# Will this change to a Trainium2 kernel pass its check?

The kernel runs 3 model parts in a row (pe, gru, lumina) on the 8 cores of one Trainium2 chip. It is written with Tile and Bass and kept as a source tree under src/, which a build step joins into one file. The check builds it, runs it in the instruction-level simulator with the race detector on, and compares the outputs with a reference. The source before the change passes.

## The change

~~~diff
--- a/src/common/softmax.py
+++ b/src/common/softmax.py
@@ -18,7 +18,7 @@
     ring.written[u] = k.pe.mark(inst)
     k.dve.after(k.pe, ring.written[u])
     ring.read[u] = (k.dve, k.dve.mark(nc.vector.reduce_max(out=out, in_=ps[:, 0:n], axis=AXIS.X)))
-def max_rows(k, m, mark, count, ring, q_row):
+def max_rows(k, m, mark, count, ring, q_row, copier):
     nc = k.nc
     u, bank = ring.take(k)
     ps = k.sb.bank(bank)[64:65, 0 : count * P]
@@ -26,8 +26,9 @@
     for i in range(count):
         inst = nc.tensor.matmul(ps[:, i * P : (i + 1) * P], lhsT=m[:, i : i + 1], rhs=k.sb.k_minus[:, :], start=True, stop=True)
     ring.written[u] = k.pe.mark(inst)
-    k.dve.after(k.pe, ring.written[u])
-    ring.read[u] = (k.dve, k.dve.mark(nc.vector.tensor_copy(q_row, ps)))
+    copier.after(k.pe, ring.written[u])
+    copy = nc.scalar.copy if copier is k.act else nc.vector.tensor_copy
+    ring.read[u] = (copier, copier.mark(copy(q_row, ps)))
     return ring.read[u][1]
 def score_unit(k, ring, q, keys, n, scale, probs, probs_free):
     nc = k.nc
--- a/src/lumina/attention.py
+++ b/src/lumina/attention.py
@@ -17,10 +17,10 @@
     warm(k, BANK_SPARE, 6)
     ring = softmax.Pass((BANK_ROWS,))
     for h in range(HEADS):
-        rows[h] = softmax.max_rows(k, sb.l_m2[:, 2 * h : 2 * h + 2], maxima[h], TILES, ring, sb.l_qa[64:65, h])
+        rows[h] = softmax.max_rows(k, sb.l_m2[:, 2 * h : 2 * h + 2], maxima[h], TILES, ring, sb.l_qa[64:65, h], k.act)
     for h in range(HEADS):
         ps = sb.bank(BANKS_SCORE[h])
-        k.pe.after(k.dve, rows[h])
+        k.pe.after(k.act, rows[h])
         for t in range(TILES):
             inst = nc.tensor.matmul(ps[:, t * TOKENS : (t + 1) * TOKENS], lhsT=sb.l_ka[:, h, t * P : (t + 1) * P], rhs=sb.l_qa[:, h], start=True, stop=True)
         k.act.after(k.pe, k.pe.mark(inst))
--- a/src/pe/attention.py
+++ b/src/pe/attention.py
@@ -22,7 +22,7 @@
         m = sb.pe_m1[:, h, 0:tiles]
         k.dve.after(*s.max_ring.read[s.max_ring.count - 1])
         mark = k.dve.mark(nc.vector.reduce_max(out=m, in_=sb.pe_m2[:, h, 0:tiles], axis=AXIS.X))
-        s.rows[job] = softmax.max_rows(k, m, mark, tiles, s.max_ring, sb.pe_qa[64:65, h, t0 : t0 + n])
+        s.rows[job] = softmax.max_rows(k, m, mark, tiles, s.max_ring, sb.pe_qa[64:65, h, t0 : t0 + n], k.dve)
     return [lambda t=t, i=i: unit(t, i) for i in range(2) for t in range(tiles)] + [finish]
 def units_of(job):
     tiles = 512 // CHUNKS[job[0]][3]
~~~

## Review

The change moves the row copy of each head in lumina from the vector engine to the scalar engine. What do the lines of src/common/softmax.py show about the ring, the marks and the waits around max_rows?

~~~text
$ cat -n src/common/softmax.py | sed -n '1,70p'
1	from src.common.names import ACT, AXIS, P
2	class Pass:
3	    def __init__(self, banks):
4	        self.banks, self.count, self.written, self.read = banks, 0, {}, {}
5	    def take(self, k):
6	        u = self.count
7	        self.count += 1
8	        if u >= len(self.banks):
9	            k.pe.after(*self.read[u - len(self.banks)])
10	        return u, self.banks[u % len(self.banks)]
11	def max_unit(k, ring, q, keys, k0, n, out):
12	    nc = k.nc
13	    u, bank = ring.take(k)
14	    ps = k.sb.bank(bank, 2)
15	    for at in range(0, n, 512):
16	        m = min(512, n - at)
17	        inst = nc.tensor.matmul(ps[:, at : at + m], lhsT=q, rhs=keys[:, k0 + at : k0 + at + m], start=True, stop=True)
18	    ring.written[u] = k.pe.mark(inst)
19	    k.dve.after(k.pe, ring.written[u])
20	    ring.read[u] = (k.dve, k.dve.mark(nc.vector.reduce_max(out=out, in_=ps[:, 0:n], axis=AXIS.X)))
21	def max_rows(k, m, mark, count, ring, q_row):
22	    nc = k.nc
23	    u, bank = ring.take(k)
24	    ps = k.sb.bank(bank)[64:65, 0 : count * P]
25	    k.pe.after(k.dve, mark)
26	    for i in range(count):
27	        inst = nc.tensor.matmul(ps[:, i * P : (i + 1) * P], lhsT=m[:, i : i + 1], rhs=k.sb.k_minus[:, :], start=True, stop=True)
28	    ring.written[u] = k.pe.mark(inst)
29	    k.dve.after(k.pe, ring.written[u])
30	    ring.read[u] = (k.dve, k.dve.mark(nc.vector.tensor_copy(q_row, ps)))
31	    return ring.read[u][1]
32	def score_unit(k, ring, q, keys, n, scale, probs, probs_free):
33	    nc = k.nc
34	    u, bank = ring.take(k)
35	    ps = k.sb.bank(bank)[:, 0 : len(keys) * n].rearrange("p (t n) -> p t n", n=n)
36	    for t, tile in enumerate(keys):
37	        inst = nc.tensor.matmul(ps[:, t], lhsT=tile, rhs=q, start=True, stop=True)
38	    ring.written[u] = k.pe.mark(inst)
39	    k.act.after(k.pe, ring.written[u])
40	    k.act.after(*probs_free)
41	    ring.read[u] = (k.act, k.act.mark(nc.scalar.activation(out=probs, in_=ps, func=ACT.Exp, scale=scale)))
42	    return ring.read[u][1]
43	def value_unit(k, out, values, probs, probs_mark, first, last):
44	    k.pe.after(k.act, probs_mark)
45	    return k.pe.mark(k.nc.tensor.matmul(out, lhsT=values, rhs=probs, start=first, stop=last))
46	def halves(odd):
47	    return (slice(64, 128), slice(0, 64)) if odd else (slice(0, 64), slice(64, 128))
48	def log(k, out, sums):
49	    return k.nc.scalar.activation(out=out, in_=sums, func=ACT.Ln)
50	def inverse(k, out, logs):
51	    return k.nc.scalar.activation(out=out, in_=logs, func=ACT.Exp, scale=-1.0)
~~~

The ring hands PE the engine and mark stored in ring.read, and max_rows returns only the mark, so every caller must pair it with the right engine. What does src/lumina/attention.py show of the other readers and writers of l_qa, BANK_ROWS and the scalar engine's order?

~~~text
$ cat -n src/lumina/attention.py | sed -n '1,80p'
1	from src.common import banks, softmax
2	from src.common.names import ACT, AXIS, P
3	from src.common.warm import warm
4	from src.lumina.config import HEADS, SCALE, TILES, TOKENS
5	BANKS_MAX, BANK_ROWS, BANKS_SCORE, BANKS_OUT, BANK_SPARE = (banks.of(n) for n in ("l_max", "l_row", "l_score", "l_out", "warm_att"))
6	def run(k, turns, v):
7	    nc, sb = k.nc, k.sb
8	    maxima, rows, probs, done = {}, {}, {}, {}
9	    k.pe.after(k.dve, turns[2].done)
10	    k.pe.after(k.act, v)
11	    for h in range(HEADS):
12	        ps = sb.bank(BANKS_MAX[h])
13	        for t in range(TILES):
14	            inst = nc.tensor.matmul(ps[:, t * TOKENS : (t + 1) * TOKENS], lhsT=sb.l_qa[:, h, t * P : (t + 1) * P], rhs=sb.l_ka[:, h], start=True, stop=True)
15	        k.dve.after(k.pe, k.pe.mark(inst))
16	        maxima[h] = k.dve.mark(nc.vector.reduce_max(out=sb.l_m2[:, 2 * h : 2 * h + 2], in_=ps.rearrange("p (t n) -> p t n", t=TILES), axis=AXIS.X))
17	    warm(k, BANK_SPARE, 6)
18	    ring = softmax.Pass((BANK_ROWS,))
19	    for h in range(HEADS):
20	        rows[h] = softmax.max_rows(k, sb.l_m2[:, 2 * h : 2 * h + 2], maxima[h], TILES, ring, sb.l_qa[64:65, h])
21	    for h in range(HEADS):
22	        ps = sb.bank(BANKS_SCORE[h])
23	        k.pe.after(k.dve, rows[h])
24	        for t in range(TILES):
25	            inst = nc.tensor.matmul(ps[:, t * TOKENS : (t + 1) * TOKENS], lhsT=sb.l_ka[:, h, t * P : (t + 1) * P], rhs=sb.l_qa[:, h], start=True, stop=True)
26	        k.act.after(k.pe, k.pe.mark(inst))
27	        probs[h] = k.act.mark(nc.scalar.activation(out=sb.l_PT[:, h].rearrange("p t n -> p (t n)"), in_=ps, func=ACT.Exp, scale=SCALE))
28	    for h in range(HEADS):
29	        k.pe.after(k.dve, maxima[h])
30	        for t in range(TILES):
31	            done[h] = softmax.value_unit(k, sb.bank(BANKS_OUT[h])[:, 0:TOKENS], sb.l_va[:, t, h], sb.l_PT[:, h, t], probs[h], t == 0, t == TILES - 1)
32	    warm(k, BANK_SPARE, 8)
33	    mixed = {}
34	    for group in ((0, 1), (2,)):
35	        slot = group[0] // 2
36	        for h in group:
37	            mine, sums = softmax.halves(h == 1)
38	            k.act.after(k.pe, done[h])
39	            inst = softmax.log(k, sb.l_lnr[mine, slot], sb.bank(BANKS_OUT[h])[sums, 0:TOKENS])
40	        k.act.chain(inst)
41	        rows = slice(0, 64 * len(group))
42	        k.dve.after(k.act, k.act.mark(softmax.inverse(k, sb.l_rl[rows, slot], sb.l_lnr[rows, slot])))
43	        for h in group:
44	            mine = softmax.halves(h == 1)[0]
45	            k.dve.after(k.pe, done[h])
46	            mixed[h] = k.dve.mark(nc.vector.tensor_mul(sb.l_mix[mine, h // 2], sb.bank(BANKS_OUT[h])[mine, 0:TOKENS], sb.l_rl[mine, slot]))
47	    return mixed
~~~

Where over the whole of src/ do l_qa, BANK_ROWS, max_rows, l_m2 and BANKS_SCORE appear, and does any other caller of max_rows exist?

~~~text
$ grep -rnE 'l_qa|BANK_ROWS|max_rows|l_m2|BANKS_SCORE|BANK_SPARE' src
src/pe/first.py:16:    angles = rope.Tables(sb.pe_angx, project.BANK_SPARE)
src/pe/first.py:27:            norm.turn(k, n, t - 2, banks.of("tile"), project.BANK_SPARE, IDLE.get(t, 0))
src/pe/first.py:52:        project.turn(k, p, 2, CHUNKS[2], angles.copied, 0, project.BANK_SPARE)
src/pe/layer.py:33:    k.cols = vectors.turn(k, loads.late, project.BANK_SPARE)
src/pe/layer.py:40:    warm(k, attention.BANKS_SCORE[1], 12)
src/pe/project.py:4:BANK_Q, BANK_K, BANKS_TURN, BANK_V, BANK_SPARE = (banks.of(n) for n in ("q", "k", "pair", "v", "spare"))
src/pe/attention.py:5:BANKS_MAX, BANKS_SCORE, BANKS_OUT = banks.of("max")[::2], banks.of("score"), banks.of("out")
src/pe/attention.py:11:        self.max_ring, self.score_ring = softmax.Pass(BANKS_MAX), softmax.Pass(BANKS_SCORE)
src/pe/attention.py:25:        s.rows[job] = softmax.max_rows(k, m, mark, tiles, s.max_ring, sb.pe_qa[64:65, h, t0 : t0 + n])
src/gru/steps.py:6:BANKS_A, BANKS_B, BANK_SPARE = banks.of("gate_a"), banks.of("gate_b"), banks.of("warm_gru")
src/gru/steps.py:90:            warm(k, BANK_SPARE, 9)
src/common/softmax.py:21:def max_rows(k, m, mark, count, ring, q_row):
src/lumina/output.py:6:BANKS, BANKS_SUM, BANKS_NORM, BANK_SPARE = (banks.of(n) for n in ("part", "sum", "l_norm", "warm_wo2"))
src/lumina/output.py:26:    warm(k, BANK_SPARE, 5)
src/lumina/output.py:40:        sb.k_eps[:, 1:2], BANKS_NORM, sb.l_h2[:, :, :], sb.l_g2[:, :], mod.vector(k, SHIFT_M, 0, KC), lambda i: warm(k, BANK_SPARE, (4, 8)[i]), gather,
src/lumina/layer.py:4:BANK_SPARE = banks.of("warm_in")
src/lumina/layer.py:18:    warm(k, BANK_SPARE, 8)
src/lumina/project.py:9:        ("lumina_gq", [(low, sb.l_qa[0:64, 0]), (high, sb.l_qa[0:64, 1])]),
src/lumina/project.py:11:        ("lumina_gqk", [(low, sb.l_qa[0:64, 2]), (high, sb.l_ka[0:64, 2])]),
src/lumina/plan.py:40:    ("l_qa", V0 + 30720, (P, 3, 256), BF, "l_in", "l_att"),
src/lumina/plan.py:46:    ("l_m2", V0 + 42496, (P, 6), BF, "l_att", "l_att"),
src/lumina/enter.py:57:    nc.vector.memset(sb.l_qa[64:128, :, :], 0.0)
src/lumina/attention.py:5:BANKS_MAX, BANK_ROWS, BANKS_SCORE, BANKS_OUT, BANK_SPARE = (banks.of(n) for n in ("l_max", "l_row", "l_score", "l_out", "warm_att"))
src/lumina/attention.py:14:            inst = nc.tensor.matmul(ps[:, t * TOKENS : (t + 1) * TOKENS], lhsT=sb.l_qa[:, h, t * P : (t + 1) * P], rhs=sb.l_ka[:, h], start=True, stop=True)
src/lumina/attention.py:16:        maxima[h] = k.dve.mark(nc.vector.reduce_max(out=sb.l_m2[:, 2 * h : 2 * h + 2], in_=ps.rearrange("p (t n) -> p t n", t=TILES), axis=AXIS.X))
src/lumina/attention.py:17:    warm(k, BANK_SPARE, 6)
src/lumina/attention.py:18:    ring = softmax.Pass((BANK_ROWS,))
src/lumina/attention.py:20:        rows[h] = softmax.max_rows(k, sb.l_m2[:, 2 * h : 2 * h + 2], maxima[h], TILES, ring, sb.l_qa[64:65, h])
src/lumina/attention.py:22:        ps = sb.bank(BANKS_SCORE[h])
src/lumina/attention.py:25:            inst = nc.tensor.matmul(ps[:, t * TOKENS : (t + 1) * TOKENS], lhsT=sb.l_ka[:, h, t * P : (t + 1) * P], rhs=sb.l_qa[:, h], start=True, stop=True)
src/lumina/attention.py:32:    warm(k, BANK_SPARE, 8)
~~~

The grep over src/ shows two callers of max_rows, both in the diff; l_qa lives from l_in to l_att and is memset in lumina/enter.py line 57. Open hazards: bank sharing of BANK_ROWS and BANKS_SCORE, the l_qa memset order, and act mark counts. Only the names l_max, l_row, l_score, l_out and warm_att are known so far for the banks of lumina attention; the numbers decide which PSUM banks coincide. What entries does src/common/banks.py hold, if the table lies there?

~~~text
$ cat -n src/common/banks.py | sed -n '1,60p'
1	from src.common.stages import STAGES
2	ROWS = (
3	    ("tile", (0, 1), "start", "qkv", ()),
4	    ("q", (2,), "start", "qkv", ()),
5	    ("k", (3,), "start", "qkv", ()),
6	    ("pair", (4, 5), "start", "qkv", ()),
7	    ("v", (6,), "start", "qkv", ()),
8	    ("spare", (7,), "start", "qkv", ()),
9	    ("max", (0, 1, 2, 3), "qkv", "att", ("tile", "q", "k")),
10	    ("score", (4, 5), "att", "att", ()),
11	    ("out", (6, 7), "att", "att", ()),
12	    ("own", (2, 3), "wo", "wo", ()),
13	    ("wo", (0, 1, 2, 3), "wo", "wo", ("own",)),
14	    ("norm", (4, 5), "wo", "wo", ()),
15	    ("mod", (7,), "wo", "up", ()),
16	    ("warm_wo", (6,), "wo", "wo", ()),
17	    ("up", (0, 1, 2, 3, 6, 7, 4, 5), "up", "up", ("mod",)),
18	    ("down", (0, 1, 2, 3), "down", "down", ()),
19	    ("rows0", (4, 7), "gru_out", "gru_out", ()),
20	    ("gate_a", (0, 1), "gru", "gru", ()),
21	    ("gate_b", (2, 3), "gru", "gru", ()),
22	    ("state", (5, 6), "down", "gru", ()),
23	    ("warm_gru", (7,), "gru", "gru", ()),
24	    ("rows1_late", (0, 1), "gru_out", "gru_out", ()),
25	    ("turn_x", (5,), "gru_out", "l_in", ()),
26	    ("turn_n", (6, 0), "gru_out", "l_in", ("rows1_late",)),
27	    ("angles", (7,), "l_in", "l_in", ()),
28	    ("warm_in", (2,), "l_in", "l_in", ()),
29	    ("pack", (0, 1, 2), "l_qkv", "l_qkv", ()),
30	    ("mean", (3, 4, 5), "l_qkv", "l_qkv", ()),
31	    ("l_v", (6, 7), "l_qkv", "l_qkv", ()),
32	    ("l_score", (0, 1, 2), "l_att", "l_att", ()),
33	    ("l_max", (3, 4, 5), "l_att", "l_att", ()),
34	    ("l_out", (3, 4, 5), "l_att", "l_att", ("l_max",)),
35	    ("l_row", (6,), "l_att", "l_att", ()),
36	    ("warm_att", (7,), "l_att", "l_att", ()),
37	    ("part", (0, 1, 2, 6), "l_wo", "l_wo", ()),
38	    ("sum", (7, 0), "l_wo", "l_wo", ("part",)),
39	    ("l_norm", (3, 4), "l_wo", "l_wo", ()),
40	    ("rows1_early", (3, 4), "l_wo", "l_wo", ("l_norm",)),
41	    ("warm_wo2", (5,), "l_wo", "l_wo", ()),
42	    ("gate", (0, 2), "l_ff", "l_ff", ()),
43	    ("gated", (1, 6), "l_ff", "l_ff", ()),
44	    ("part2", (3, 4, 5, 7), "l_down", "l_down", ()),
45	    ("sum2", (0, 6), "l_down", "l_down", ()),
46	    ("rows2", (1, 2), "l_down", "l_down", ()),
47	)
48	def checked(rows):
49	    stage, table = STAGES.index, {}
50	    for i, (name, banks, first, last, _) in enumerate(rows):
51	        for other, others, a, b, _ in rows[:i]:
52	            meet = stage(first) <= stage(b) and stage(a) <= stage(last) and set(banks) & set(others)
53	            assert not meet or other in rows[i][4], (other, name)
54	        table[name] = banks
55	    return table
56	TABLE = checked(ROWS)
57	def of(name):
58	    banks = TABLE[name]
59	    return banks[0] if len(banks) == 1 else banks
~~~

Line 57 of src/lumina/enter.py clears rows 64 to 127 of l_qa with the vector engine, and the row copy now comes from the scalar engine. What order do the lines of this file set between that memset and later engines?

~~~text
$ cat -n src/lumina/enter.py | sed -n '1,75p'
1	from src.common import banks, consts, norm, rope
2	from src.common.lines import Batch
3	from src.common.names import ALU, P
4	from src.lumina import load, mod
5	from src.lumina.config import EPS, ORDER, SHIFT_A, XC
6	BANK_X, BANKS_N, BANK_ANGLES = banks.of("turn_x"), banks.of("turn_n"), banks.of("angles")
7	NALL = ("nalla", "nallb")
8	def turn(k, rows, mark, bank, out, copier):
9	    chunks = out.shape[1]
10	    ps = k.sb.bank_bf(bank)[:, 0 : chunks * 32]
11	    k.pe.after(*mark)
12	    for c in range(chunks):
13	        inst = k.nc.tensor.transpose(ps[:, c * 32 : (c + 1) * 32], rows[:, c * P : (c + 1) * P], k.sb.k_ident[0:32, 0:32])
14	    copier.after(k.pe, k.pe.mark(inst))
15	    copy = k.nc.scalar.copy if copier is k.act else k.nc.vector.tensor_copy
16	    return copier.mark(copy(out.rearrange("p c t -> p (c t)"), ps))
17	def norm_and_send(k, g, rows_marks):
18	    nc, sb = k.nc, k.sb
19	    y = sb.g_y1[0:32, 1]
20	    rows_mark = rows_marks[1]
21	    for i, cols in enumerate((slice(0, 512), slice(512, 768))):
22	        k.dve.after(k.act, rows_marks[i])
23	        inst = nc.vector.bn_stats(sb.v_st[0:32, 0, i], y[:, cols])
24	    k.dve.chain(inst)
25	    stats = k.dve.mark(nc.vector.bn_aggr(sb.v_mv[0:32, 0], sb.v_st[0:32, 0].rearrange("p a b -> p (a b)")))
26	    rs = sb.v_rs[0:32, 0:1]
27	    k.pool.after(k.dve, stats)
28	    k.pool.chain(nc.gpsimd.tensor_scalar_add(rs, sb.v_mv[0:32, 0, 1:2], EPS))
29	    root = k.pool.mark(consts.inverse_root(k, rs, 1, 32))
30	    k.dve.after(k.pool, root)
31	    k.dve.after(k.dve, stats)
32	    marks, parts = [], ((slice(0, 384), slice(0, 3)), (slice(384, 768), slice(3, 6)))
33	    for cols, _ in parts:
34	        n, x = sb.l_n[0:32, cols], y[:, cols]
35	        marks.append(k.dve.mark(nc.vector.tensor_scalar(out=n, in0=x, scalar1=sb.v_mv[0:32, 0, 0:1], scalar2=rs, op0=ALU.subtract, op1=ALU.mult)))
36	    k.pe.after(k.act, g.heads[6])
37	    k.pe.after(k.dve, g.tails[6])
38	    x = turn(k, y, (k.act, rows_mark), BANK_X, sb.l_xT[:, :, :], k.act)
39	    for i, (cols, chunks) in enumerate(parts):
40	        copier = (k.act, k.dve)[i]
41	        k.pool.after(copier, turn(k, sb.l_n[0:32, cols], (k.dve, marks[i]), BANKS_N[i], sb.l_nT[:, chunks], copier))
42	        k.x.gather(NALL[i], sb.l_nall[:, :, chunks].rearrange("p r c t -> p r (c t)"), sb.l_nT[:, chunks].rearrange("p c t -> p (c t)"), (k.pool, "mod"))
43	    return x
44	def load_angles(k):
45	    batch = Batch(k.tc, "l_angles")
46	    k.pool.after(k.pe, k.down_done)
47	    load.angles(k, batch)
48	    return batch
49	def tables(k, batch):
50	    sb = k.sb
51	    batch.done(k.pool)
52	    angles = rope.Tables(sb.l_angx, BANK_ANGLES)
53	    angles.add(k, [(sb.l_angn[:, i], out[:, :].rearrange("p (c s b) -> p s c b", s=2, b=16)) for i, out in enumerate((sb.l_cosT, sb.l_sinT))])
54	    return angles.copied
55	def blank(k):
56	    nc, sb = k.nc, k.sb
57	    nc.vector.memset(sb.l_qa[64:128, :, :], 0.0)
58	    nc.vector.memset(sb.l_ka[64:128, :, :], 1.0)
59	    return k.dve.mark(nc.vector.memset(sb.l_va[:, :, :, :], 1.0))
60	def spread(k, gains):
61	    sb, marks = k.sb, []
62	    k.act.after(k.dve, gains)
63	    k.dve.after(k.dve, gains)
64	    for i, c in enumerate(ORDER):
65	        dst = sb.l_hT[:, c].rearrange("p (r t) -> p r t", t=32)
66	        line = (k.dve, k.act, k.dve)[i % 3]
67	        k.x.arrived(line, NALL[i // XC])
68	        marks.append((line, norm.affine(k, line, dst, sb.l_nall[:, :, c % XC], sb.l_g1[:, c : c + 1], mod.vector(k, SHIFT_A, c))))
69	    return marks
~~~

The earlier grep shows src/lumina/project.py naming rows 0 to 63 of l_qa and l_ka. What writes them here, and which mark is v that PE awaits in attention line 10?

~~~text
$ cat -n src/lumina/project.py | sed -n '1,75p'
1	from src.common import banks, norm, rope, vectors
2	from src.common.names import ACT, ALU, P
3	from src.lumina.config import KC, ORDER, TILES, TOKENS
4	BANKS, BANKS_MEAN, BANKS_V = banks.of("pack"), banks.of("mean"), banks.of("l_v")
5	LOADS = (("l_qkv0",), ("l_qkv1",), ("l_qkv2", "l_qkv3"))
6	def packs(sb):
7	    low, high = slice(0, 64), slice(64, 128)
8	    return (
9	        ("lumina_gq", [(low, sb.l_qa[0:64, 0]), (high, sb.l_qa[0:64, 1])]),
10	        ("lumina_gk", [(low, sb.l_ka[0:64, 0]), (high, sb.l_ka[0:64, 1])]),
11	        ("lumina_gqk", [(low, sb.l_qa[0:64, 2]), (high, sb.l_ka[0:64, 2])]),
12	    )
13	def product(k, i, h):
14	    nc, sb = k.nc, k.sb
15	    ps = sb.bank(BANKS[i])[:, 0:TOKENS]
16	    for key in LOADS[i]:
17	        k.stream.wait(k.pe, key)
18	    for j, c in enumerate(ORDER):
19	        k.pe.after(*h[j])
20	        inst = nc.tensor.matmul(ps, lhsT=sb.l_w_qkv[:, c, i * P : (i + 1) * P], rhs=sb.l_hT[:, c], start=(j == 0), stop=(j == KC - 1))
21	    raw = k.pe.mark(inst)
22	    k.act.after(k.pe, raw)
23	    return raw, k.act.mark(nc.scalar.activation(out=sb.l_sq[:, i], in_=ps, func=ACT.Square))
24	def head_norm(k, i, raw, square, gain):
25	    nc, sb = k.nc, k.sb
26	    ms = sb.bank(BANKS_MEAN[i])[:, 0:TOKENS]
27	    k.pe.after(k.act, square)
28	    mean = k.pe.mark(nc.tensor.matmul(ms, lhsT=sb.k_head[:, :], rhs=sb.l_sq[:, i], start=True, stop=True))
29	    m = norm.root(k, BANKS_MEAN[i], TOKENS, mean, 1, sb.k_eps[:, 1:2], sb.l_ln[:, i], sb.l_rs[:, i])
30	    k.dve.after(k.pe, raw)
31	    k.dve.after(k.act, m)
32	    return k.dve.mark(nc.vector.scalar_tensor_tensor(out=sb.l_qg[:, i], in0=sb.bank(BANKS[i])[:, 0:TOKENS], scalar=vectors.col(k, gain), in1=sb.l_rs[:, i], op0=ALU.mult, op1=ALU.mult))
33	def values(k, t, h):
34	    nc, sb = k.nc, k.sb
35	    ps = sb.bank(BANKS_V[t])[:, 0:192]
36	    k.stream.wait(k.pe, "l_qkv4")
37	    for c in range(KC):
38	        inst = nc.tensor.matmul(ps, lhsT=sb.l_hT[:, c, t * P : (t + 1) * P], rhs=sb.l_w_qkv[:, c, 384:576], start=(c == 0), stop=(c == KC - 1))
39	    k.act.after(k.pe, k.pe.mark(inst))
40	    for head in range(3):
41	        at = 64 * (head % 2)
42	        inst = nc.scalar.copy(sb.l_va[:, t, head, at : at + 64], ps[:, 64 * head : 64 * head + 64])
43	    return k.act.mark(inst)
44	def run(k, h, tables, ones):
45	    sb = k.sb
46	    raws, squares, turns = {}, {}, {}
47	    plan = packs(sb)
48	    k.pe.after(k.act, tables)
49	    raws[0], squares[0] = product(k, 0, h)
50	    raws[1], squares[1] = product(k, 1, h)
51	    normed = {0: head_norm(k, 0, raws[0], squares[0], plan[0][0])}
52	    raws[2], squares[2] = product(k, 2, h)
53	    normed[1] = head_norm(k, 1, raws[1], squares[1], plan[1][0])
54	    k.act.after(k.dve, ones)
55	    values(k, 0, h)
56	    normed[2] = head_norm(k, 2, raws[2], squares[2], plan[2][0])
57	    for i in range(3):
58	        if i == 1:
59	            v = values(k, 1, h)
60	        k.dve.after(k.act, tables)
61	        turns[i] = rope.rotate(k, sb.l_qg[:, i], (k.dve, normed[i]), TOKENS, sb.l_cosT[:, :], sb.l_sinT[:, :], BANKS[i], (k.dve, normed[i]), sb.l_t1[:, i], sb.l_t2[:, i], plan[i][1])
62	    return turns, v
~~~

The printed lines show l_row alone in bank 6 within l_att, l_v using bank 6 before and part after; enter line 15 already copies PSUM with the scalar engine. What do mark, after and chain in src/common/lines.py really emit, and do they skip waits?

~~~text
$ cat -n src/common/lines.py | sed -n '1,60p'
1	class Line:
2	    def __init__(self, tc, engine, name):
3	        self.e, self.name = engine, name
4	        self.sem = tc.alloc_semaphore(f"line_{name}")
5	        self.n = 0
6	        self.seen = {}
7	    def mark(self, inst):
8	        inst.then_inc(self.sem, 1)
9	        self.n += 1
10	        return self.n
11	    def chain(self, inst):
12	        value = self.mark(inst)
13	        self.after(self, value)
14	        return value
15	    def after(self, line, value):
16	        if value and self.seen.get(line.name, 0) < value:
17	            self.e.wait_ge(line.sem, value)
18	            self.seen[line.name] = value
19	class Batch:
20	    def __init__(self, tc, name):
21	        self.name, self.sem, self.n = name, tc.alloc_semaphore(f"batch_{name}"), 0
22	    def load(self, engine, out, in_):
23	        engine.dma_start(out=out, in_=in_).then_inc(self.sem, 16)
24	        self.n += 16
25	        return self
26	    def done(self, line):
27	        if line.seen.get(self.name, 0) < self.n:
28	            line.e.wait_ge(self.sem, self.n)
29	            line.seen[self.name] = self.n
~~~

The wait at attention line 9 rests on turns[2].done, which project line 61 gets from rope.rotate. Which engines write l_qa and l_ka in src/common/rope.py, and what does done cover?

~~~text
$ cat -n src/common/rope.py | sed -n '1,75p'
1	from src.common.names import ALU, P
2	class Tables:
3	    def __init__(self, wide, bank):
4	        self.wide, self.bank, self.turned, self.copied = wide, bank, 0, 0
5	    def add(self, k, jobs):
6	        nc, sb = k.nc, k.sb
7	        k.pool.after(k.pe, self.turned)
8	        for i, (angles, _) in enumerate(jobs):
9	            n = angles.shape[1]
10	            for h in range(2):
11	                src = angles.unsqueeze(3).broadcast_to([P, n, 32, 2])
12	                spread = k.pool.mark(nc.gpsimd.tensor_copy(self.wide[:, 4 * i : 4 * i + n, h], src))
13	        k.pe.after(k.pool, spread)
14	        k.pe.after(k.act, self.copied)
15	        ps = sb.bank_bf(self.bank)
16	        for i, (angles, _) in enumerate(jobs):
17	            for t in range(angles.shape[1]):
18	                src = self.wide[:, 4 * i + t].rearrange("p h i two -> p (h i two)")
19	                inst = nc.tensor.transpose(ps[:, (4 * i + t) * P : (4 * i + t + 1) * P], src, sb.k_ident[:, :])
20	        self.turned = k.pe.mark(inst)
21	        k.act.after(k.pe, self.turned)
22	        for i, (angles, out) in enumerate(jobs):
23	            cols = ps[:, 4 * i * P : (4 * i + angles.shape[1]) * P]
24	            self.copied = k.act.mark(nc.scalar.copy(out, cols.rearrange("p (t c b) -> p t c b", c=8, b=16)))
25	class Turn:
26	    turned = sin = done = None
27	def rotate(k, raw, raw_mark, n, cos, sin, bank, bank_free, t1, t2, outs):
28	    nc, sb, r = k.nc, k.sb, Turn()
29	    ps = sb.bank(bank)[:, 0:n]
30	    k.pe.after(*raw_mark)
31	    k.pe.after(*bank_free)
32	    r.turned = k.pe.mark(nc.tensor.matmul(ps, lhsT=sb.k_turn[:, :], rhs=raw, start=True, stop=True))
33	    k.dve.after(*raw_mark)
34	    nc.vector.tensor_mul(t1, raw, cos)
35	    k.dve.after(k.pe, r.turned)
36	    r.sin = k.dve.chain(nc.vector.tensor_mul(t2, ps, sin))
37	    for rows, dst in outs:
38	        inst = nc.vector.tensor_tensor(out=dst, in0=t1[rows], in1=t2[rows], op=ALU.add)
39	    r.done = k.dve.mark(inst)
40	    return r
~~~

The part banks 0, 1, 2 and 6 follow l_score and l_row, and bank 6 now has the scalar engine as its last reader. What waits stand before the PE writes those banks in src/lumina/output.py?

~~~text
$ cat -n src/lumina/output.py | sed -n '1,60p'
1	from src.common import banks, norm
2	from src.common.names import P
3	from src.common.warm import warm
4	from src.lumina import mod, reduce
5	from src.lumina.config import GATE_A, KC, OWN, SHIFT_M, TOKENS, WIDTH, XC
6	BANKS, BANKS_SUM, BANKS_NORM, BANK_SPARE = (banks.of(n) for n in ("part", "sum", "l_norm", "warm_wo2"))
7	def partials(k, mixed):
8	    nc, sb = k.nc, k.sb
9	    spreads = []
10	    for h in range(3):
11	        k.pe.after(k.dve, mixed[h])
12	    for i in range(2):
13	        k.stream.wait(k.pe, f"l_w_o{i}")
14	    for m in range(KC):
15	        ps = sb.bank(BANKS[m % 4])[:, 0:TOKENS]
16	        cols = slice(m * P, (m + 1) * P)
17	        if m >= 4:
18	            k.pe.after(*spreads[m - 4])
19	        nc.tensor.matmul(ps, lhsT=sb.l_w_o[:, 0, cols], rhs=sb.l_mix[:, 0], start=True, stop=False)
20	        mark = k.pe.mark(nc.tensor.matmul(ps, lhsT=sb.l_w_o[0:64, 1, cols], rhs=sb.l_mix[0:64, 1], start=False, stop=True))
21	        spreads.append(reduce.spread(k, m, ps, mark))
22	        if m % reduce.HALF == reduce.HALF - 1:
23	            reduce.send(k, "att", spreads, "nallb")
24	def finish(k, x_mark):
25	    nc, sb = k.nc, k.sb
26	    warm(k, BANK_SPARE, 5)
27	    k.dve.after(k.act, x_mark)
28	    for half in range(2):
29	        chunks = slice(reduce.HALF * half, reduce.HALF * (half + 1))
30	        x2 = sb.l_x2[:, chunks]
31	        reduce.gated(k, "att", half, BANKS_SUM[half], GATE_A, x2)
32	        k.dve.mark(nc.vector.tensor_add(sb.l_x2b[:, chunks], x2, sb.l_xT[:, :, :]))
33	        x2_mark = k.dve.mark(nc.vector.tensor_add(x2, x2, sb.l_xT[:, :, :]))
34	    def gather(half, mark):
35	        chunks = slice(6 * half, 6 * half + 6)
36	        k.pool.after(k.dve, mark)
37	        k.x.gather(f"h2{'ab'[half]}", sb.l_h2all[:, :, chunks].rearrange("p r c t -> p r (c t)"), sb.l_h2[:, chunks].rearrange("p c t -> p (c t)"), (k.pool, "att1"))
38	    norm.short_norm(
39	        k, x2_mark, sb.l_x2[:, :, :], sb.l_x2b[:, :, :], sb.l_c[:, :, :], sb.l_sq2[:, :, :], sb.l_rstd[:, 1], sb.l_rstd[:, 0], KC, OWN, WIDTH,
40	        sb.k_eps[:, 1:2], BANKS_NORM, sb.l_h2[:, :, :], sb.l_g2[:, :], mod.vector(k, SHIFT_M, 0, KC), lambda i: warm(k, BANK_SPARE, (4, 8)[i]), gather,
41	    )
42	    return x2_mark
~~~

The second caller passes k.dve and stores the mark in s.rows at line 25. With which engine do the lines of src/pe/attention.py pair that mark?

~~~text
$ cat -n src/pe/attention.py | sed -n '1,80p'
1	from src.common import banks, softmax, tables
2	from src.common.names import AXIS, P
3	from src.pe.config import CHUNKS, SCALE, TILES
4	PIECES = ((0, 640), (640, 640))
5	BANKS_MAX, BANKS_SCORE, BANKS_OUT = banks.of("max")[::2], banks.of("score"), banks.of("out")
6	JOBS = [(j, h) for j in range(len(CHUNKS)) for h in range(2)]
7	LEAD = 1
8	LATER = (1, 3)
9	class State:
10	    def __init__(self):
11	        self.max_ring, self.score_ring = softmax.Pass(BANKS_MAX), softmax.Pass(BANKS_SCORE)
12	        self.rows, self.scored, self.weighed, self.inverse, self.divided = {}, {}, {}, {}, {}
13	def max_units(k, s, job):
14	    sb, nc = k.sb, k.nc
15	    j, h = job
16	    _, _, t0, n, _, _ = CHUNKS[j]
17	    tiles = n // P
18	    def unit(t, i):
19	        k0, width = PIECES[i]
20	        softmax.max_unit(k, s.max_ring, sb.pe_qa[:, h, t0 + t * P : t0 + (t + 1) * P], sb.pe_ka[:, h], k0, width, sb.pe_m2[:, h, t, i : i + 1])
21	    def finish():
22	        m = sb.pe_m1[:, h, 0:tiles]
23	        k.dve.after(*s.max_ring.read[s.max_ring.count - 1])
24	        mark = k.dve.mark(nc.vector.reduce_max(out=m, in_=sb.pe_m2[:, h, 0:tiles], axis=AXIS.X))
25	        s.rows[job] = softmax.max_rows(k, m, mark, tiles, s.max_ring, sb.pe_qa[64:65, h, t0 : t0 + n])
26	    return [lambda t=t, i=i: unit(t, i) for i in range(2) for t in range(tiles)] + [finish]
27	def units_of(job):
28	    tiles = 512 // CHUNKS[job[0]][3]
29	    return [(job, t, tiles) for t in range(0, TILES, tiles)]
30	def score(k, s, job, t, tiles):
31	    sb, (j, h) = k.sb, job
32	    _, _, t0, n, _, _ = CHUNKS[j]
33	    probs = (sb.pe_PT0, sb.pe_PT1)[h]
34	    if t == 0:
35	        k.pe.after(k.dve, s.rows[job])
36	    free = (k.pe, s.weighed.get((j - 1, h, t + tiles - 1)))
37	    keys = [sb.pe_ka[:, h, u * P : (u + 1) * P] for u in range(t, t + tiles)]
38	    s.scored[job, t] = softmax.score_unit(k, s.score_ring, sb.pe_qa[:, h, t0 : t0 + n], keys, n, SCALE, probs[:, t : t + tiles, 0:n], free)
39	def value(k, s, job, t, tiles):
40	    sb, (j, h) = k.sb, job
41	    n = CHUNKS[j][3]
42	    probs = (sb.pe_PT0, sb.pe_PT1)[h]
43	    if t == 0:
44	        k.pe.after(k.dve, s.divided.get((j - 1, h)))
45	    for u in range(t, t + tiles):
46	        s.weighed[j, h, u] = softmax.value_unit(k, sb.bank(BANKS_OUT[h])[:, 0:n], sb.pe_va[:, u, h * P : h * P + P], probs[:, u, 0:n], s.scored[job, t], u == 0, u == TILES - 1)
47	def invert(k, s, job):
48	    sb, (j, h) = k.sb, job
49	    n = CHUNKS[j][3]
50	    mine, sums = softmax.halves(h == 1)
51	    k.act.after(k.pe, s.weighed[j, h, TILES - 1])
52	    k.act.after(k.dve, s.divided.get((j - 1, h)))
53	    k.act.chain(softmax.log(k, sb.pe_ln[mine, 0:n], sb.bank(BANKS_OUT[h])[sums, 0:n]))
54	    s.inverse[job] = k.act.mark(softmax.inverse(k, sb.pe_rl[mine, 0:n], sb.pe_ln[mine, 0:n]))
55	def divide(k, s, job):
56	    sb, (j, h) = k.sb, job
57	    _, _, _, n, each, own = CHUNKS[j]
58	    mine = softmax.halves(h == 1)[0]
59	    src = sb.bank(BANKS_OUT[h])[mine, 0:n].rearrange("p (c w) -> p c w", w=each)
60	    rec = sb.pe_rl[mine, 0:n].rearrange("p (c w) -> p c w", w=each)
61	    k.dve.after(k.act, s.inverse[job])
62	    s.divided[job] = k.dve.mark(k.nc.vector.tensor_mul(sb.pe_mix[mine, :, own : own + each], src, rec))
63	    if h == 1:
64	        k.pool.after(k.dve, s.divided[job])
65	        k.x.scatter(f"mix{j}", sb.pe_mixall[:, :, own : own + each], sb.pe_mix[:, :, own : own + each])
66	def begin(k, p):
67	    s = State()
68	    s.maxes = [call for job in JOBS for call in max_units(k, s, job)]
69	    k.pe.after(k.dve, p.turns[1, 0].done)
70	    k.pe.after(k.pool, p.blank)
71	    for which in range(2):
72	        k.pe.after(k.act, p.raw[2, which])
73	    for _ in range(4):
74	        s.maxes.pop(0)()
75	    return s
76	def run(k, p, s):
77	    k.pe.after(k.dve, p.turns[2, 1].done)
78	    tables.use(k, tables.ATTENTION)
79	    maxes = s.maxes
80	    units = [unit for job in JOBS for unit in units_of(job)]
~~~

The value in the copied row is the product of l_m2 and k_minus. Where in src/ are k_minus and scalar.copy, to show the scale of the matrix and the other shapes that the scalar copy already meets?

~~~text
$ grep -rnE 'k_minus|minus|scalar\.copy|softmax\.Pass' src
src/pe/norm.py:42:    s.copied[t] = k.act.mark(nc.scalar.copy(dst, ps.rearrange("p k (c b) -> p k c b", b=16)))
src/pe/output.py:43:        parts.append((sb.pe_x2b[:, m], k.act, k.act.mark(nc.scalar.copy(sb.pe_x2b[:, m], sb.pe_x2[:, m]))))
src/pe/mlp.py:59:    wide = k.act.mark(nc.scalar.copy(sb.pe_y0n[:, 0], a))
src/pe/project.py:23:    bias = k.act.mark(nc.scalar.copy(sb.pe_cvb[:, :], pv))
src/pe/attention.py:11:        self.max_ring, self.score_ring = softmax.Pass(BANKS_MAX), softmax.Pass(BANKS_SCORE)
src/gru/output.py:22:        marks.append(k.act.mark(nc.scalar.copy(out[0:n, cols], ps[:, cols])))
src/gru/state.py:24:    head = k.act.mark(nc.scalar.copy(sb.g_hT[:, 0:4, s], a.rearrange("p (j b) -> p j b", b=32)))
src/gru/steps.py:38:    g.copied[s] = k.act.mark(k.nc.scalar.copy(sb.g_xn[:, s % 2], sb.bank(BANKS_B[s % 2])[:, EACH : 2 * EACH]))
src/common/consts.py:6:    ("k_minus", 1024, (P, P), BF, "start", "end"),
src/common/consts.py:22:    minus = nc.inline_tensor((-np.eye(P)).astype(ml_dtypes.bfloat16), name="const_minus")
src/common/consts.py:24:    batch.load(nc.scalar, sb.k_minus[:, :], minus[:, :])
src/common/rope.py:24:            self.copied = k.act.mark(nc.scalar.copy(out, cols.rearrange("p (t c b) -> p t c b", c=8, b=16)))
src/common/vectors.py:55:    k.pool.after(k.act, k.act.mark(nc.scalar.copy(sb.v_cols[:, 0:n], ps)))
src/common/softmax.py:27:        inst = nc.tensor.matmul(ps[:, i * P : (i + 1) * P], lhsT=m[:, i : i + 1], rhs=k.sb.k_minus[:, :], start=True, stop=True)
src/lumina/reduce.py:7:    line, copy = ((k.act, k.nc.scalar.copy), (k.dve, k.nc.vector.tensor_copy))[m % 2]
src/lumina/mlp.py:52:        line, copy = ((k.act, nc.scalar.copy), (k.dve, nc.vector.tensor_copy))[half]
src/lumina/project.py:42:        inst = nc.scalar.copy(sb.l_va[:, t, head, at : at + 64], ps[:, 64 * head : 64 * head + 64])
src/lumina/enter.py:15:    copy = k.nc.scalar.copy if copier is k.act else k.nc.vector.tensor_copy
src/lumina/attention.py:18:    ring = softmax.Pass((BANK_ROWS,))
~~~

The printed lines show k_minus as a negative identity in bfloat16.

## Verdict

1. The change moves the three lumina row copies from bank 6 to row 64 of l_qa from DVE to ACT. The pe caller passes k.dve and its consumer (pe/attention line 35) still waits on k.dve.
2. Marks: each Line has its own semaphore and count (lines.py 4-9). The ring stores copier with mark, so take makes PE wait on ACT; the score loop waits on k.act with ACT marks.
3. Overwrite of l_qa: the max matmuls precede the row matmuls on PE, and the copy waits for written[u]. ACT follows the DVE memset through ones (project line 54).
4. Lost DVE waits: max_rows still makes PE wait for every maxima[h], which follows the rotations on DVE. This covers banks 0-2 for l_score and 3-5 for l_out.
5. Bank 6: l_v was read by ACT, and PE waits on v. PE has waited on rows[2] before part reuses the bank.
6. Blocking: ACT waits for row matmuls, which need DVE maxima and earlier ACT copies. The Exp work is emitted later, so there is no cycle.
7. DVE waits on done[h] and on the ACT inverse before its next writes, as before.
8. Values: k_minus is a negative identity and l_m2 is bfloat16, so the copied row is exactly representable. The heaviest open risk is an ACT limit for one partition at 64; it is weighed as small. The kernel likely passes.

Forecast: passes.

## The check

~~~text
tile_stack_pe_gru_lumina.py: 46 modules, 1836 lines
Relative error of output 0 in the simulator: 2.944e-03
Relative error of output 1 in the simulator: 3.911e-03
Relative error of output 2 in the simulator: 4.373e-03
1 passed
~~~

## What the pass rests on

The check passed, with relative errors of 2.944e-03 to 4.373e-03. The choice that carries the change is likely line 23 of src/lumina/attention.py, where PE now waits on k.act. Does the kernel fail when that wait alone is removed?

Line 23 of src/lumina/attention.py orders the score matmuls, which read l_qa, after the ACT copy into row 64. The ring of one bank makes PE wait for copies 0 and 1 before the next row matmuls, so heads 0 and 1 stay covered by Pass.take. Head 2 has no later take: without line 23, the score matmuls of head 2 read row 64 while nothing orders them after the ACT copy for head 2.

~~~diff
--- a/src/lumina/attention.py
+++ b/src/lumina/attention.py
@@ -20,7 +20,6 @@
         rows[h] = softmax.max_rows(k, sb.l_m2[:, 2 * h : 2 * h + 2], maxima[h], TILES, ring, sb.l_qa[64:65, h], k.act)
     for h in range(HEADS):
         ps = sb.bank(BANKS_SCORE[h])
-        k.pe.after(k.act, rows[h])
         for t in range(TILES):
             inst = nc.tensor.matmul(ps[:, t * TOKENS : (t + 1) * TOKENS], lhsT=sb.l_ka[:, h, t * P : (t + 1) * P], rhs=sb.l_qa[:, h], start=True, stop=True)
         k.act.after(k.pe, k.pe.mark(inst))
~~~

A data race: the race detector likely reports RaceCondition between the ACT copy into l_qa row 64 of head 2 and a PE score matmul that reads l_qa of head 2.

~~~text
tile_stack_pe_gru_lumina.py: 46 modules, 1835 lines
E   concourse.bass_interp.WorkerRaceCondition: Worker process crashed during simulation: 1 (exit code 1), 2 (exit code 1), 3 (exit code 1), 4 (exit code 1), 5 (exit code 1), 6 (exit code 1), 7 (exit code 1), 8 (exit code 1)
E   Worker 1 raised bass_rust.RaceCondition: Single-core race (core 0)
E   READ(timed_kernel/l_qa_205) without proper synchronization with prior op WRITE(timed_kernel/l_qa_205) which is Activation instruction #205, but this READ is only synchronized with Activation instructions through #204.
E   Prior Instruction I-3685 : ACT TensorCopy wait:S[line_pe]>=303 out=[dt.bfloat16@timed_kernel/l_qa_205_set+49664:[[768, 1], [1, 256]]] in=[dt.float32@psum_banks_set+265216:[[4096, 1], [1, 256]]]  update:S[line_act]++1 layer=timed_kernel
E   Current Instruction I-3694 :  PE Matmult out=[dt.float32@psum_banks_set+1024:[[4096, 128], [1, 256]]] in=[dt.bfloat16@timed_kernel/l_qa_205_set+512:[[768, 128], [1, 256]], dt.bfloat16@timed_kernel/l_ka_206_set+512:[[768, 128], [1, 128]]] start_tensor_calc=True stop_tensor_calc=True tile_size=(128, 128) tile_position=(0, 0)  layer=timed_kernel
E   Prior WRITE AP: PhysicalAccessPattern(ap=[[768, 1], [1, 256]], offset=49664, dtype=dt.bfloat16, dynamic_ap_info=None, memref='timed_kernel/l_qa_205', memsetref='timed_kernel/l_qa_205_set', shape_register=None, bass_ap=None)
E   Current READ AP: PhysicalAccessPattern(ap=[[768, 128], [1, 256]], offset=512, dtype=dt.bfloat16, dynamic_ap_info=None, memref='timed_kernel/l_qa_205', memsetref='timed_kernel/l_qa_205_set', shape_register=None, bass_ap=None)
E   Shadow view of prior WRITE:2170
E   Shadow view of current READ:2172
E   Prior Instruction Traceback:
E     File "test_sim_stack_pe_gru_lumina.py", line 1161, in test_tile_stack_pe_gru_lumina
E       _rtest()
E     File "test_sim_stack_pe_gru_lumina.py", line 867, in test_tile_stack_pe_gru_lumina
E       _ret = tile_stack_pe_gru_lumina_kernel(tc, ins, outs)
E     File "src/main.py:35, in tile_stack_pe_gru_lumina_kernel
E       schedule__run(k)
E     File "src/schedule.py:13, in schedule__run
E       schedule__stages(k)
E     File "src/schedule.py:29, in schedule__stages
E       lumina_layer__heads(k, angles.mark, ones)
E     File "src/lumina/layer.py:21, in lumina_layer__heads
E       return lumina_output__partials(k, lumina_attention__run(k, turns, v))
E     File "src/lumina/attention.py:20, in lumina_attention__run
E       rows[h] = common_softmax__max_rows(k, sb.l_m2[:, 2 * h : 2 * h + 2], maxima[h], lumina_config__TILES, ring, sb.l_qa[64:65, h], k.act)
E     File "src/common/softmax.py:31, in common_softmax__max_rows
E       ring.read[u] = (copier, copier.mark(copy(q_row, ps)))
E   Current Instruction Traceback:
E     File "test_sim_stack_pe_gru_lumina.py", line 1161, in test_tile_stack_pe_gru_lumina
E       _rtest()
E     File "test_sim_stack_pe_gru_lumina.py", line 867, in test_tile_stack_pe_gru_lumina
E       _ret = tile_stack_pe_gru_lumina_kernel(tc, ins, outs)
E     File "src/main.py:35, in tile_stack_pe_gru_lumina_kernel
E       schedule__run(k)
E     File "src/schedule.py:13, in schedule__run
E       schedule__stages(k)
E     File "src/schedule.py:29, in schedule__stages
E       lumina_layer__heads(k, angles.mark, ones)
E     File "src/lumina/layer.py:21, in lumina_layer__heads
E       return lumina_output__partials(k, lumina_attention__run(k, turns, v))
E     File "src/lumina/attention.py:24, in lumina_attention__run
E       inst = nc.tensor.matmul(ps[:, t * lumina_config__TOKENS : (t + 1) * lumina_config__TOKENS], lhsT=sb.l_ka[:, h, t * common_names__P : (t + 1) * common_names__P], rhs=sb.l_qa[:, h], start=True, stop=True)
E   caused by RuntimeError: in instruction I-3694: OpDebugInfo(OpDebugInfoData { op_name: None, tensorizer_id: None, filename: Some("tile_stack_pe_gru_lumina.py"), lineno: Some(986), bass_funcname: Some("lumina_attention__run"), kernel_name: Some("test_tile_stack_pe_gru_lumina:timed_kernel"), 
E   (The other workers' errors are in this exception's `raised`, and on stderr.)
1 failed
~~~

## Why

In src/common/softmax.py, max_rows stores the copier beside its mark in ring.read, so Pass.take makes PE wait on line_act for the copies of heads 0 and 1. No take follows the copy of head 2; line 23 of src/lumina/attention.py supplies that wait before its score matmuls read l_qa. The changed kernel passed. With line 23 removed, the race detector reported RaceCondition between the ACT copy into row 64 of head 2 (#205) and a score matmul of head 2, synchronized only through #204. The runs do not isolate the waits in Pass.take, the maxima wait or the reuse of bank 6.

In these runs, the score matmuls held where PE had waited for the row copies on the line of the engine that made them, and raced for head 2 where the wait for its copy was gone.

Read before the verdict: src/common/softmax.py:1-70, src/lumina/attention.py:1-80, src/common/banks.py:1-60, src/lumina/enter.py:1-75, src/lumina/project.py:1-75, src/common/lines.py:1-60, src/common/rope.py:1-75, src/lumina/output.py:1-60, src/pe/attention.py:1-80.
